# Will this change to a Trainium2 kernel pass its check?

The kernel runs 3 model parts in a row (amd135, samvit, qwen05) on the 8 cores of one Trainium2 chip. It is written with Tile and Bass and kept as a source tree under src/, which a build step joins into one file. The check builds it, runs it in the instruction-level simulator with the race detector on, and compares the outputs with a reference. The source before the change passes.

## The change

~~~diff
--- a/src/amd135/feed.py
+++ b/src/amd135/feed.py
@@ -13,14 +13,18 @@
         k.nc.tensor.wait_ge(s.summed, i + 1)
         norm.flip_blocks(k, sb.xn, i, FLIP[i])
     norm.keep_warm(k, 3, 6)
+    def wide(n, i):
+        name, signal = (("gate", s.gate_done), ("up", s.up_done))[i]
+        c = slice(512 * n, 512 * n + 512)
+        mlp.expand(k, n, lambda b: w[f"{name}{b // 2}"][:, b % 2, c], EXPAND[n % 2][i], signal, n == 0 and i == 0)
     def both(n):
-        for i, (name, signal) in enumerate((("gate", s.gate_done), ("up", s.up_done))):
-            c = slice(512 * n, 512 * n + 512)
-            mlp.expand(k, n, lambda b: w[f"{name}{b // 2}"][:, b % 2, c], EXPAND[n % 2][i], signal, n == 0 and i == 0)
+        wide(n, 0)
+        wide(n, 1)
     def down(n):
         mlp.contract(k, n, w[f"down{n}"], n == PIECES - 1)
-    both(0)
-    both(1)
+    for i in range(2):
+        wide(0, i)
+        wide(1, i)
     mlp.flip_hid(k, 0)
     both(2)
     down(0)
--- a/src/schedule.py
+++ b/src/schedule.py
@@ -87,25 +87,27 @@
         prologue(k, now(a0, "k"), now(a0, "q v"))
         k.odd = nc.sync.partition_id() % 2
         stream.small(k, "masks", s.masks, consts.half_masks(k))
-        stream.start(k, "stream", now(a0, "o"))
+        stream.start(k, "stream", now(a0, "o gate0"))
         transformer(
             k, (lambda: amd_heads.run(k, 0, a0), lambda: amd_attend.run(k, 0), lambda: amd_feed.run(k, 0, a0, False)),
-            ([], behind(s.scored, 1, now(a0, "gate0 gate1 gate2 up0 up1")),
-             behind(s.joined, 2, now(a0, "up2 down0 down1 down2 down3")), now(a1, "k q v o gate0 gate1 gate2")),
+            ([], behind(s.scored, 1, now(a0, "gate1 gate2 up0 up1")),
+             behind(s.joined, 2, now(a0, "up2 down0 down1 down2 down3")), now(a1, "k q v o gate0")),
             after=lambda: later_tables(k),
         )
         transformer(
             k, (lambda: amd_heads.run(k, 1, a1), lambda: amd_attend.run(k, 1), lambda: amd_feed.run(k, 1, a1, True)),
-            ([], behind(s.scored, 13, now(a1, "up0 up1 up2 down0")),
-             behind(s.joined, 4, now(a1, "down1 down2 down3")), now(w, "k q v o up0 up1 up2")),
+            ([], behind(s.scored, 13, now(a1, "gate1 gate2 up0 up1")),
+             behind(s.joined, 4, now(a1, "up2 down0 down1 down2 down3")), now(w, "k q v")),
             waiting=lambda: later_columns(k),
         )
         stream.small(k, "cache", s.cached, qwen_loads.cache_keys(k))
+        stream.start(k, "stream", now(w, "o up0"))
         transformer(
-            k, (lambda: sam_heads.run(k, w), lambda: sam_attend.run(k), None), ([], behind(s.scored, 25, now(w, "up3 up4 up5 down0"))),
-            shared=[k.sb.gather], waiting=lambda: qwen_cache.run(k), beside=lambda cc: exchange.gather_rows(k, cc, exchange.SLOTS, k.sb.xb[:]), between=lambda: store(k, outs[0]),
+            k, (lambda: sam_heads.run(k, w), lambda: sam_attend.run(k), None), ([], behind(s.scored, 25, now(w, "up1 up2 up3"))),
+            shared=[k.sb.gather], waiting=lambda: qwen_cache.run(k), beside=lambda cc: exchange.gather_rows(k, cc, exchange.SLOTS, k.sb.xb[:]),
         )
-        decode(k, w, behind(s.joined, 6, now(w, "down1 down2 down3 down4 down5")))
+        store(k, outs[0])
+        decode(k, w, behind(s.joined, 6, now(w, "down0 up4 down1 up5 down2 down3 down4 down5")))
 def decode(k, sam, loads):
     nc, q = k.nc, open_plan(k)
     w = qwen_loads.pieces(k)
~~~

## Review

The change reorders the gate and up expansions in src/amd135/feed.py and moves weight loads in src/schedule.py. The question for this look is how src/schedule.py defines now, behind, transformer and decode, and where each load list is issued.

~~~text
$ cat -n src/schedule.py | sed -n '1,80p'
1	from types import SimpleNamespace
2	from concourse import mybir
3	from src.common import attention, consts, exchange, stream
4	from src.common.arena import open_arena
5	from src.common.signals import open_signals
6	from src.amd135 import attend as amd_attend
7	from src.amd135 import config as amd_config
8	from src.amd135 import feed as amd_feed
9	from src.amd135 import heads as amd_heads
10	from src.amd135 import loads as amd_loads
11	from src.samvit import attend as sam_attend
12	from src.samvit import config as sam_config
13	from src.samvit import feed as sam_feed
14	from src.samvit import heads as sam_heads
15	from src.samvit import loads as sam_loads
16	from src.qwen05 import attend as qwen_attend
17	from src.qwen05 import cache as qwen_cache
18	from src.qwen05 import feed as qwen_feed
19	from src.qwen05 import last as qwen_last
20	from src.qwen05 import loads as qwen_loads
21	from src.qwen05 import project as qwen_project
22	from src.qwen05.plan import open_plan
23	IN_ORDER = {mybir.EngineType.PE, mybir.EngineType.DVE, mybir.EngineType.SP, mybir.EngineType.Pool}
24	def gains_late(ins):
25	    sam = [(ins[f"samvit_{n}"][:], at) for n, at in (("g_a", sam_config.GAIN_A), ("b_a", sam_config.BIAS_A), ("g_m", sam_config.GAIN_M), ("b_m", sam_config.BIAS_M))]
26	    return [(src, at - 24) for src, at in sam + qwen_loads.vectors(ins)]
27	def prologue(k, first, rest):
28	    nc, sb, ins = k.nc, k.sb, k.ins
29	    nc.sync.dma_start(out=sb.xb[:], in_=ins["amd135_x"][:, :])
30	    consts.load_tables(k)
31	    for _, out, src in consts.gain_rows(sb.gains_raw, [(ins["amd135_g_a"][:, :], 0), (ins["amd135_g_m"][:, :], 12)]):
32	        nc.sync.dma_start(out=out, in_=src)
33	    stream.start(k, "stream", first)
34	    nc.sync.dma_start(out=sb.cos[:, 0, :], in_=ins["amd135_cos"][:, :])
35	    nc.sync.dma_start(out=sb.sin[:, 1, :], in_=ins["amd135_sin"][:, :])
36	    stream.start(k, "stream", rest)
37	    attention.prepare(k)
38	    nc.vector.memset(sb.ones_f[:], 1.0)
39	    nc.vector.memset(sb.gains_late[:], 0.0)
40	    nc.vector.tensor_copy(sb.x[:], sb.xb[:])
41	    consts.gains_to_columns(k, sb.gains_raw, 24, 0, 5)
42	    nc.scalar.copy(sb.cos[:, 1, :], sb.cos[:, 0, :])
43	    nc.scalar.mul(sb.sin[:, 0, :], sb.sin[:, 1, :], -1.0)
44	def later_tables(k):
45	    sb = k.sb
46	    late = consts.gain_rows(sb.gains_late, gains_late(k.ins)) + qwen_loads.turn_rows(k, sb.gains_late)
47	    stream.small(k, "late", k.s.late, late + sam_loads.bias_rows(k) + sam_loads.position_biases(k))
48	def later_columns(k):
49	    consts.gains_to_columns(k, k.sb.gains_late, 50, 24, 5)
50	    qwen_loads.turn_matrix(k)
51	    sam_loads.scale_positions(k)
52	def store(k, out):
53	    k.nc.sync.dma_start(out=out[:, :].rearrange("(r p) f -> p r f", r=8), in_=k.sb.gather[:])
54	def transformer(k, stages, loads, shared=(), beside=None, waiting=None, after=None, between=None):
55	    heads, attend, feed = stages
56	    with exchange.open_attention(k, shared) as cc:
57	        stream.start(k, "stream", loads[0])
58	        heads()
59	        exchange.send_heads(k, cc)
60	        if beside:
61	            beside(cc)
62	        if waiting:
63	            waiting()
64	        stream.start(k, "stream", loads[1])
65	        if after:
66	            after()
67	        attend()
68	        exchange.send_full_mix(k, cc)
69	        exchange.send_half_mix(k, cc)
70	    if between:
71	        between()
72	    if feed:
73	        stream.start(k, "stream", loads[2])
74	        feed()
75	        stream.start(k, "stream", loads[3])
76	def run(tc, ins, outs):
77	    nc = tc.nc
78	    arena = open_arena(nc)
79	    k = SimpleNamespace(tc=tc, nc=nc, ins=ins, outs=outs, arena=arena, sb=arena.sb, banks=arena.banks, whole=arena.whole, s=open_signals(tc))
80	    a0, a1, w = amd_loads.pieces(k, 0), amd_loads.pieces(k, 1), sam_loads.pieces(k)
~~~

Lines 66 to 75 show that between runs after the attention block and that loads[2] starts directly before feed and loads[3] after it, so with feed None the store keeps its place. How do now, behind and decode work in the rest of src/schedule.py?

~~~text
$ cat -n src/schedule.py | sed -n '80,159p'
80	    a0, a1, w = amd_loads.pieces(k, 0), amd_loads.pieces(k, 1), sam_loads.pieces(k)
81	    s = k.s
82	    def now(w, names):
83	        return [(w[n], None, 0) for n in names.split()]
84	    def behind(signal, count, loads):
85	        return [(loads[0][0], signal, count)] + loads[1:]
86	    with tc.manual_schedule(engines=IN_ORDER):
87	        prologue(k, now(a0, "k"), now(a0, "q v"))
88	        k.odd = nc.sync.partition_id() % 2
89	        stream.small(k, "masks", s.masks, consts.half_masks(k))
90	        stream.start(k, "stream", now(a0, "o"))
91	        transformer(
92	            k, (lambda: amd_heads.run(k, 0, a0), lambda: amd_attend.run(k, 0), lambda: amd_feed.run(k, 0, a0, False)),
93	            ([], behind(s.scored, 1, now(a0, "gate0 gate1 gate2 up0 up1")),
94	             behind(s.joined, 2, now(a0, "up2 down0 down1 down2 down3")), now(a1, "k q v o gate0 gate1 gate2")),
95	            after=lambda: later_tables(k),
96	        )
97	        transformer(
98	            k, (lambda: amd_heads.run(k, 1, a1), lambda: amd_attend.run(k, 1), lambda: amd_feed.run(k, 1, a1, True)),
99	            ([], behind(s.scored, 13, now(a1, "up0 up1 up2 down0")),
100	             behind(s.joined, 4, now(a1, "down1 down2 down3")), now(w, "k q v o up0 up1 up2")),
101	            waiting=lambda: later_columns(k),
102	        )
103	        stream.small(k, "cache", s.cached, qwen_loads.cache_keys(k))
104	        transformer(
105	            k, (lambda: sam_heads.run(k, w), lambda: sam_attend.run(k), None), ([], behind(s.scored, 25, now(w, "up3 up4 up5 down0"))),
106	            shared=[k.sb.gather], waiting=lambda: qwen_cache.run(k), beside=lambda cc: exchange.gather_rows(k, cc, exchange.SLOTS, k.sb.xb[:]), between=lambda: store(k, outs[0]),
107	        )
108	        decode(k, w, behind(s.joined, 6, now(w, "down1 down2 down3 down4 down5")))
109	def decode(k, sam, loads):
110	    nc, q = k.nc, open_plan(k)
111	    w = qwen_loads.pieces(k)
112	    with exchange.open_exchange(k, [q.rows_in, q.messages, q.parts, k.sb.gather], 4) as cc:
113	        for t in (q.q_blocks, q.tile_max):
114	            nc.gpsimd.memset(t[:], 0.0)
115	        stream.start(k, "stream", loads)
116	        sam_feed.run(k, sam)
117	        stream.start(k, "stream", [(w[n], None, 0) for n in ("qkv", "past_v")])
118	        for n in ("gate", "up"):
119	            nc.vector.memset(w[n][:, :, 608:640], 0.0)
120	        stream.start(k, "stream", [(w[n], None, 0) for n in ("o", "gate", "up", "down")])
121	        exchange.send(cc, 0, q.rows_in[:], k.sb.xb[1:32:2, :], "R (S b) f -> S b R f", q.rows_in[:])
122	        qwen_project.run(k, q, w)
123	        exchange.gather_rows(k, cc, 3, k.sb.xb[:])
124	        qwen_attend.run(k, q, w)
125	        exchange.send(cc, 1, q.messages[:].rearrange("p r a n -> p r (a n)"), q.message[:].rearrange("p a n -> p (a n)"), "R p f -> S p R f", q.messages[:], repeat=True)
126	        qwen_feed.run(k, q, w)
127	        exchange.send(cc, 2, q.parts[:], q.part[:], "R p f -> S p R f", q.parts[:], repeat=True)
128	        stream.pause(k, "pause", k.s.q_dve, 30)
129	        store(k, k.outs[1])
130	        qwen_last.run(k, q)
131	    nc.sync.dma_start(out=k.outs[2][:, :], in_=q.y[:])
~~~

src/schedule.py lines 84 to 85 put a semaphore wait on the first piece of a list, and line 115 starts the moved pieces in decode. How does src/common/stream.py issue a list: which engine, which queue and what wait?

~~~text
$ cat -n src/common/stream.py | sed -n '1,39p'
1	from src.common.arena import ring_piece
2	class Piece:
3	    def __init__(self, k, name, place, offset, shape, loads):
4	        self.tensor = ring_piece(k.nc, k.arena, name, offset, shape)
5	        self.place = place
6	        self.loads = [(cut(self.tensor), src) for cut, src in loads]
7	    def __getitem__(self, index):
8	        return self.tensor[index]
9	def rows_of(src):
10	    return src.rearrange("(b p) n -> p b n", p=128)
11	def whole(t):
12	    return t[:]
13	def head_rows(src):
14	    heads = src.rearrange("(j t e) n -> e j t n", j=4, t=3)
15	    return [
16	        (lambda t: t[0:64, 0:4, :], heads[:, :, 0, :]), (lambda t: t[64:128, 0:4, :], heads[:, :, 2, :]),
17	        (lambda t: t[0:64, 4:6, :], heads[:, 0:4:2, 1, :]), (lambda t: t[64:128, 4:6, :], heads[:, 1:4:2, 1, :]),
18	    ]
19	def start(k, name, loads):
20	    nc, done = k.nc, {}
21	    if not loads:
22	        return
23	    with k.tc.tile_critical(name=name, done=done):
24	        for piece, signal, count in loads:
25	            if signal is not None:
26	                nc.sync.wait_ge(signal, count)
27	            sem = k.s.ring[piece.place]
28	            for out, src in piece.loads:
29	                nc.sync.dma_start(out=out, in_=src).then_inc(sem, 16)
30	            done[(sem, 16 * len(piece.loads))] = [piece[:]]
31	def small(k, name, signal, loads):
32	    nc = k.nc
33	    tensors = {id(t): t for t, _, _ in loads}
34	    with nc.allow_non_contiguous_dma(reason="small rows"), k.tc.tile_critical(name=name, done={(signal, 16 * len(loads)): [t[:] for t in tensors.values()]}):
35	        for _, out, src in loads:
36	            nc.sync.dma_start(out=out, in_=src).then_inc(signal, 16)
37	def pause(k, name, signal, count):
38	    with k.tc.tile_critical(name=name, done={}):
39	        k.nc.sync.wait_ge(signal, count)
~~~

The moved pieces come from amd_loads.pieces and sam_loads.pieces. Which arena bytes does src/amd135/loads.py give to each piece of the two AMD layers?

~~~text
$ cat -n src/amd135/loads.py | sed -n '1,17p'
1	from src.common.stream import Piece, head_rows, rows_of, whole
2	from src.amd135.config import PIECES
3	BLOCK = 9216
4	GATE, UP, DOWN = 4 * BLOCK, 4 * BLOCK + 24576, 4 * BLOCK + 49152
5	def pieces(k, layer):
6	    ins, w = k.ins, {}
7	    for i, n in enumerate("kqv"):
8	        w[n] = Piece(k, f"amd{layer}_{n}", i, BLOCK * i, [128, 6, 768], [(whole, rows_of(ins[f"amd135_w_{n}"][layer, :, :]))])
9	    w["o"] = Piece(k, f"amd{layer}_o", 3, BLOCK * 3, [128, 6, 768], head_rows(ins["amd135_w_o"][layer, :, :]))
10	    for name, place, at in (("gate", 4, GATE), ("up", 7, UP)):
11	        for i in range(3):
12	            rows = rows_of(ins[f"amd135_w_{name}"][layer, 256 * i : 256 * i + 256, :])
13	            w[f"{name}{i}"] = Piece(k, f"amd{layer}_{name}{i}", place + i, at + 8192 * i, [128, 2, 2048], [(whole, rows)])
14	    for n in range(PIECES):
15	        rows = rows_of(ins["amd135_w_down"][layer, 512 * n : 512 * n + 512, :])
16	        w[f"down{n}"] = Piece(k, f"amd{layer}_down{n}", 10 + n, DOWN + 6144 * n, [128, 4, 768], [(whole, rows)])
17	    return w
~~~

The SAM pieces o, up0 to up2, up4, up5, down0 and down1 change their place in the stream. Which arena bytes does src/samvit/loads.py give to each of them?

~~~text
$ cat -n src/samvit/loads.py | sed -n '1,37p'
1	from concourse import bass
2	from src.common.kinds import OP
3	from src.common.stream import Piece, head_rows, rows_of, whole
4	from src.samvit.config import PIECES, ROW_UP, ROWS
5	def pieces(k):
6	    ins, w = k.ins, {}
7	    for i, n in enumerate("kqv"):
8	        w[n] = Piece(k, f"sam_{n}", i, 9216 * i, [128, 6, 768], [(whole, rows_of(ins[f"samvit_w_{n}"][:, :]))])
9	    w["o"] = Piece(k, "sam_o", 3, 27648, [128, 6, 768], head_rows(ins["samvit_w_o"][:, :]))
10	    for n in range(PIECES):
11	        c = slice(512 * n, 512 * n + 512)
12	        w[f"up{n}"] = Piece(k, f"sam_up{n}", 4 + n, 36864 + 6144 * n, [128, 6, 512], [(whole, rows_of(ins["samvit_w_up"][:, c]))])
13	        w[f"down{n}"] = Piece(k, f"sam_down{n}", 10 + n, 73728 + 6144 * n, [128, 4, 768], [(whole, rows_of(ins["samvit_w_down"][c, :]))])
14	    return w
15	def bias_rows(k):
16	    ins, rows = k.ins, k.sb.rows
17	    out = [(rows, rows[p : p + 1, c : c + 768], ins[f"samvit_b_{name}"][:].unsqueeze(0)) for name, (p, c) in ROWS.items()]
18	    up = ins["samvit_b_up"][:].unsqueeze(0)
19	    for i, n in ((0, 4), (4, 2)):
20	        p, c = ROW_UP[i]
21	        out.append((rows, rows[p : p + 1, c : c + 512 * n], up[:, 512 * i : 512 * (i + n)]))
22	    return out
23	def position_biases(k):
24	    sb, src, out = k.sb, k.ins["samvit_pos_bias"], []
25	    def window(head, first, n):
26	        at = src[head, first]
27	        return bass.AP(at.tensor, at.offset, [[1, n], [1, 256]])
28	    for block in range(2):
29	        first = 896 - 128 * block
30	        out.append((sb.pos_full, sb.pos_full[:, block, :], window(bass.ds(k.odd * 2, 1), slice(first, first + 256), 128)))
31	        lo = 64 * (1 - block)
32	        first = 896 + lo - 64 * block
33	        out.append((sb.pos_half, sb.pos_half[lo : lo + 64, :], window(slice(1, 2), bass.ds(first - k.odd * 64, 256), 64)))
34	    return out
35	def scale_positions(k):
36	    for t in (k.sb.pos_full, k.sb.pos_half):
37	        k.nc.vector.tensor_scalar(t[:], t[:], 8.0, None, OP.mult)
~~~

The change makes src/amd135/feed.py run gate for pieces 0 and 1 before up for both. Which tiles, waits and counts do its other lines use, including EXPAND and the activation work?

~~~text
$ cat -n src/amd135/feed.py | sed -n '1,80p'
1	from src.common import attention, mlp, norm, outproj
2	from src.common.mlp import DOWN, EXPAND, FLIP
3	from src.amd135.config import EPS, GAIN_M, PIECES, WIDTH
4	def pe(k, w):
5	    s, sb = k.s, k.sb
6	    outproj.flip_full(k)
7	    outproj.join(k, w["o"], (0, 1, 2, 3))
8	    norm.keep_warm(k, 8, 6)
9	    outproj.flip_half(k)
10	    outproj.join(k, w["o"], (4, 5), None)
11	    norm.keep_warm(k, 3, 6)
12	    for i in range(2):
13	        k.nc.tensor.wait_ge(s.summed, i + 1)
14	        norm.flip_blocks(k, sb.xn, i, FLIP[i])
15	    norm.keep_warm(k, 3, 6)
16	    def both(n):
17	        for i, (name, signal) in enumerate((("gate", s.gate_done), ("up", s.up_done))):
18	            c = slice(512 * n, 512 * n + 512)
19	            mlp.expand(k, n, lambda b: w[f"{name}{b // 2}"][:, b % 2, c], EXPAND[n % 2][i], signal, n == 0 and i == 0)
20	    def down(n):
21	        mlp.contract(k, n, w[f"down{n}"], n == PIECES - 1)
22	    both(0)
23	    both(1)
24	    mlp.flip_hid(k, 0)
25	    both(2)
26	    down(0)
27	    mlp.flip_hid(k, 1)
28	    both(3)
29	    mlp.flip_hid(k, 2)
30	    down(1)
31	    down(2)
32	    mlp.flip_hid(k, 3)
33	    down(3)
34	def act(k, st):
35	    nc, s, sb = k.nc, k.s, k.sb
36	    outproj.mix_operand(k, nc.scalar.copy, nc.scalar.wait_ge, 0)
37	    outproj.mix_operand(k, nc.scalar.copy, nc.scalar.wait_ge, 1)
38	    nc.scalar.wait_ge(s.widened, 2)
39	    norm.square(k, sb.x[:], sb.hid[:].rearrange("p a f -> p (a f)")[:, 0:768], st)
40	    nc.scalar.wait_ge(s.scaled, 1)
41	    for n in range(PIECES):
42	        mlp.bend_gate(k, n, st[:, 3:4])
43	        if n:
44	            mlp.hid_out(k, n - 1)
45	    mlp.hid_out(k, PIECES - 1)
46	def dve(k, st, gain, last):
47	    nc, s, sb = k.nc, k.s, k.sb
48	    outproj.add_residual(k, sb.xn, (0, 1), s.joined, 1, s.summed)
49	    for i in range(2):
50	        norm.gain_blocks(k, sb.hT2, gain, i, FLIP[i])
51	    outproj.add_residual(k, sb.x, (0, 1), s.joined, 1, s.widened)
52	    nc.vector.wait_ge(s.scaled, 1)
53	    for n in range(PIECES):
54	        mlp.gate_times_up(k, n, st[:, 4:5])
55	    outproj.add_residual(k, sb.xb, DOWN, s.down_done, 2 * PIECES - 1, s.next_in)
56	    if not last:
57	        outproj.add_residual(k, sb.x, DOWN, s.down_done, 2 * PIECES - 1, s.next_x)
58	def run(k, layer, w, last):
59	    s, sb, bank = k.s, k.sb, k.whole
60	    st, gain = sb.stats_m, sb.gains[:, GAIN_M[layer] : GAIN_M[layer] + 6]
61	    done = {
62	        (s.mix_flipped, 2): [sb.mixF[:], sb.mixH[:]],
63	        (s.mix_ready, 2): [],
64	        (s.joined, 2): [sb.mixT[:], w["o"][:]],
65	        (s.summed, 2): [], (s.widened, 2): [], (s.cleared, 1): [sb.kq[:]],
66	        (s.squared, 1): [], (s.scaled, 1): [sb.minus_half[:]], (s.pool_step, 3): [],
67	        (s.flipped, 2): [sb.xn[:]],
68	        (s.operand, 2): [sb.gains[:]],
69	        (s.gate_done, PIECES): [w[f"gate{i}"][:] for i in range(3)],
70	        (s.up_done, PIECES): [w[f"up{i}"][:] for i in range(3)] + [sb.hT2[:]],
71	        (s.bent, PIECES): [], (s.bent_twice, PIECES): [],
72	        (s.hid_done, PIECES): [sb.gated[:], st[:], bank[0], bank[2]],
73	        (s.hid_flipped, PIECES): [sb.hid[:], sb.tables[:]],
74	        (s.hid_ready, PIECES): [bank[4], bank[5]],
75	        (s.down_done, 2 * PIECES): [w[f"down{n}"][:] for n in range(PIECES)] + [sb.hidT[:]],
76	        (s.next_in, 2): [sb.x[:], sb.xb[:], bank[6], bank[7]],
77	    }
78	    if not last:
79	        done[(s.next_x, 2)] = [sb.x[:], bank[6], bank[7]]
80	    with k.tc.tile_critical(name=f"amd{layer}_feed", done=done):
~~~

The feed code calls expand, contract and flip_hid in src/common/mlp.py. Which banks do they write, and which semaphores do they wait for and increment?

~~~text
$ cat -n src/common/mlp.py | sed -n '1,61p'
1	from src.common.kinds import ACT, BF, OP
2	EXPAND, FLIP, DOWN = ((2, 3), (0, 1)), (4, 5), (6, 7)
3	def expand(k, n, rhs, bank, signal, first_waits, row=None):
4	    nc, sb, s = k.nc, k.sb, k.s
5	    if n == 1:
6	        nc.tensor.wait_ge(s.widened, 2)
7	    if n >= 2:
8	        nc.tensor.wait_ge(s.hid_done, n - 1)
9	    for b in range(6):
10	        if first_waits and b in (0, 3):
11	            nc.tensor.wait_ge(s.operand, 1 + b // 3)
12	        last = nc.tensor.matmul(k.banks[bank], lhsT=sb.hT2[:, b, :], rhs=rhs(b), start=b == 0, stop=b == 5 and row is None)
13	    if row is not None:
14	        p, c = row
15	        last = nc.tensor.matmul(k.banks[bank], lhsT=sb.ones[p : p + 1, :], rhs=sb.rows[p : p + 1, c : c + 512], start=False, stop=True)
16	    last.then_inc(signal, 1)
17	def flip_hid(k, n):
18	    nc, sb, s = k.nc, k.sb, k.s
19	    nc.tensor.wait_ge(s.hid_done, n + 1)
20	    if n >= 2:
21	        nc.tensor.wait_ge(s.hid_ready, n - 1)
22	    ps = k.banks[FLIP[n % 2]][:, 0:256].bitcast(BF)
23	    for b in range(4):
24	        last = nc.tensor.transpose(ps[:, b * 128 : b * 128 + 128], sb.hid[:, n % 2, b * 128 : b * 128 + 128], sb.ident)
25	    last.then_inc(s.hid_flipped, 1)
26	def contract(k, n, w, last_piece, row=None):
27	    nc, sb, s = k.nc, k.sb, k.s
28	    nc.tensor.wait_ge(s.hid_ready, n + 1)
29	    for i, bank in enumerate(DOWN):
30	        c = slice(i * 384, i * 384 + 384)
31	        for b in range(4):
32	            last = nc.tensor.matmul(
33	                k.banks[bank][:, 0:384], lhsT=sb.hidT[:, n % 3, b, :], rhs=w[:, b, c],
34	                start=n == 0 and b == 0, stop=last_piece and b == 3 and row is None,
35	            )
36	        if last_piece and row is not None:
37	            p, at = row
38	            last = nc.tensor.matmul(k.banks[bank][:, 0:384], lhsT=sb.ones[p : p + 1, :], rhs=sb.rows[p : p + 1, at + c.start : at + c.stop], start=False, stop=True)
39	        last.then_inc(s.down_done, 1)
40	def bend_gate(k, n, half_scale):
41	    nc, sb, s = k.nc, k.sb, k.s
42	    nc.scalar.wait_ge(s.gate_done, n + 1)
43	    if n >= 2:
44	        nc.scalar.wait_ge(s.hid_done, n - 1)
45	    nc.scalar.activation(sb.gated[:, n % 2, :], k.banks[EXPAND[n % 2][0]], ACT.Tanh, scale=half_scale).then_inc(s.bent, 1)
46	def hid_out(k, n):
47	    nc, sb, s = k.nc, k.sb, k.s
48	    nc.scalar.wait_ge(s.hid_flipped, n + 1)
49	    ps = k.banks[FLIP[n % 2]][:, 0:256].bitcast(BF)
50	    nc.scalar.copy(sb.hidT[:, n % 3].rearrange("p b t -> p (b t)"), ps).then_inc(s.hid_ready, 1)
51	def gate_times_up(k, n, half_square):
52	    nc, sb, s = k.nc, k.sb, k.s
53	    g, u = (k.banks[b] for b in EXPAND[n % 2])
54	    t = sb.gated[:, n % 2, :]
55	    nc.vector.wait_ge(s.bent, n + 1)
56	    nc.vector.scalar_tensor_tensor(t, t, 1.0, g, OP.add, OP.mult).then_inc(s.bent_twice, 1)
57	    nc.vector.wait_ge(s.bent_twice, n + 1)
58	    nc.vector.wait_ge(s.up_done, n + 1)
59	    if n >= 2:
60	        nc.vector.wait_ge(s.hid_flipped, n - 1)
61	    nc.vector.scalar_tensor_tensor(sb.hid[:, n % 2, :], t, half_square, u, OP.mult, OP.mult).then_inc(s.hid_done, 1)
~~~

src/amd135/loads.py lines 7 to 16 and src/samvit/loads.py lines 7 to 13 give overlapping bytes and shared places, so hazards are early overwrites of ring bytes and shared ring semaphores. The PE order moves a widened wait earlier. The absolute counts in behind depend on who increments scored and joined. Which lines of src/ name these two semaphores, the widened one or the ring semaphores?

~~~text
$ grep -rnE '\.(scored|joined|widened|ring)\b|ring_piece|tile_critical' src
src/qwen05/last.py:10:    with k.tc.tile_critical(name="last", done=done):
src/qwen05/feed.py:10:    with k.tc.tile_critical(name="share", done=done):
src/qwen05/project.py:71:    with k.tc.tile_critical(name="project", done=done):
src/qwen05/cache.py:9:    with k.tc.tile_critical(name="cache", done=done):
src/qwen05/attend.py:95:    with k.tc.tile_critical(name="cached", done=done):
src/samvit/feed.py:44:    outproj.add_residual(k, sb.x, (0, 1), s.joined, 1, s.widened)
src/samvit/feed.py:45:    nc.vector.wait_ge(s.widened, 2)
src/samvit/feed.py:62:        (s.joined, 2): [sb.mixT[:], w["o"][:]],
src/samvit/feed.py:63:        (s.widened, 2): [],
src/samvit/feed.py:75:    with k.tc.tile_critical(name="sam_feed", done=done):
src/samvit/attend.py:29:    with k.tc.tile_critical(name="sam_attend", done=done):
src/samvit/heads.py:13:    with k.tc.tile_critical(name="sam_heads", done=done):
src/schedule.py:93:            ([], behind(s.scored, 1, now(a0, "gate0 gate1 gate2 up0 up1")),
src/schedule.py:94:             behind(s.joined, 2, now(a0, "up2 down0 down1 down2 down3")), now(a1, "k q v o gate0 gate1 gate2")),
src/schedule.py:99:            ([], behind(s.scored, 13, now(a1, "up0 up1 up2 down0")),
src/schedule.py:100:             behind(s.joined, 4, now(a1, "down1 down2 down3")), now(w, "k q v o up0 up1 up2")),
src/schedule.py:105:            k, (lambda: sam_heads.run(k, w), lambda: sam_attend.run(k), None), ([], behind(s.scored, 25, now(w, "up3 up4 up5 down0"))),
src/schedule.py:108:        decode(k, w, behind(s.joined, 6, now(w, "down1 down2 down3 down4 down5")))
src/common/arena.py:75:def ring_piece(nc, arena, name, offset, shape, kind=BF):
src/common/stream.py:1:from src.common.arena import ring_piece
src/common/stream.py:4:        self.tensor = ring_piece(k.nc, k.arena, name, offset, shape)
src/common/stream.py:23:    with k.tc.tile_critical(name=name, done=done):
src/common/stream.py:27:            sem = k.s.ring[piece.place]
src/common/stream.py:34:    with nc.allow_non_contiguous_dma(reason="small rows"), k.tc.tile_critical(name=name, done={(signal, 16 * len(loads)): [t[:] for t in tensors.values()]}):
src/common/stream.py:38:    with k.tc.tile_critical(name=name, done={}):
src/common/mlp.py:6:        nc.tensor.wait_ge(s.widened, 2)
src/common/signals.py:12:    s.ring = [tc.alloc_semaphore(f"ring{i}") for i in range(RING)]
src/common/outproj.py:35:            last.then_inc(s.joined, 1)
src/common/attention.py:26:    last.then_inc(s.scored, 1)
src/common/attention.py:29:    nc.vector.wait_ge(s.scored, i + 1)
src/common/attention.py:127:        (s.scored, 12): [],
src/amd135/feed.py:38:    nc.scalar.wait_ge(s.widened, 2)
src/amd135/feed.py:48:    outproj.add_residual(k, sb.xn, (0, 1), s.joined, 1, s.summed)
src/amd135/feed.py:51:    outproj.add_residual(k, sb.x, (0, 1), s.joined, 1, s.widened)
src/amd135/feed.py:64:        (s.joined, 2): [sb.mixT[:], w["o"][:]],
src/amd135/feed.py:65:        (s.summed, 2): [], (s.widened, 2): [], (s.cleared, 1): [sb.kq[:]],
src/amd135/feed.py:80:    with k.tc.tile_critical(name=f"amd{layer}_feed", done=done):
src/amd135/attend.py:33:    with k.tc.tile_critical(name=f"amd{layer}_attend", done=done):
src/amd135/heads.py:11:    with k.tc.tile_critical(name=f"amd{layer}_heads", done=done):
src/build.py:196:        out += LOADED[name].joined()
~~~

The new SAM order down0, up4, down1, up5 sits behind joined 6, so the order in which the SAM feed needs the pieces decides whether it can block. What do src/samvit/feed.py lines 1 to 79 show?

~~~text
$ cat -n src/samvit/feed.py | sed -n '1,79p'
1	from src.common import mlp, norm, outproj
2	from src.common.kinds import ACT, BF
3	from src.common.mlp import DOWN, EXPAND, FLIP
4	from src.samvit.config import BIAS_M, EPS, GAIN_M, PIECES, ROW_UP, ROWS
5	def pe(k, w):
6	    s, sb = k.s, k.sb
7	    outproj.flip_full(k)
8	    outproj.join(k, w["o"], (0, 1, 2, 3))
9	    norm.keep_warm(k, 8, 6)
10	    outproj.flip_half(k)
11	    outproj.join(k, w["o"], (4, 5), ROWS["o"])
12	    norm.keep_warm(k, 12, 6)
13	    for i in range(2):
14	        k.nc.tensor.wait_ge(s.centered, i + 1)
15	        norm.flip_blocks(k, sb.xn, i, FLIP[i])
16	    def up(n):
17	        mlp.expand(k, n, lambda b: w[f"up{n}"][:, b, :], EXPAND[n % 2][0], s.up_done, n == 0, ROW_UP[n])
18	    def down(n):
19	        mlp.contract(k, n, w[f"down{n}"], n == PIECES - 1, ROWS["down"])
20	    up(0)
21	    up(1)
22	    for n in range(3):
23	        mlp.flip_hid(k, n)
24	        up(n + 2)
25	        down(n)
26	    mlp.flip_hid(k, 3)
27	    up(5)
28	    mlp.flip_hid(k, 4)
29	    down(3)
30	    down(4)
31	    mlp.flip_hid(k, 5)
32	    down(5)
33	def act(k):
34	    nc, s, sb = k.nc, k.s, k.sb
35	    outproj.mix_operand(k, nc.scalar.copy, nc.scalar.wait_ge, 0)
36	    outproj.mix_operand(k, nc.scalar.copy, nc.scalar.wait_ge, 1)
37	    for n in range(PIECES):
38	        nc.scalar.wait_ge(s.up_done, n + 1)
39	        if n >= 2:
40	            nc.scalar.wait_ge(s.hid_flipped, n - 1)
41	        nc.scalar.activation(sb.hid[:, n % 2, :], k.banks[EXPAND[n % 2][0]], ACT.Gelu_apprx_tanh).then_inc(s.hid_done, 1)
42	def dve(k, st, gain, bias):
43	    nc, s, sb = k.nc, k.s, k.sb
44	    outproj.add_residual(k, sb.x, (0, 1), s.joined, 1, s.widened)
45	    nc.vector.wait_ge(s.widened, 2)
46	    norm.moments(k, sb.x, st)
47	    norm.center(k, sb.x, sb.xn, st)
48	    for i in range(2):
49	        norm.gain_bias_blocks(k, sb.hT2, gain, bias, i, FLIP[i])
50	    for n in range(PIECES):
51	        nc.vector.wait_ge(s.hid_flipped, n + 1)
52	        ps = k.banks[FLIP[n % 2]][:, 0:256].bitcast(BF)
53	        nc.vector.tensor_copy(sb.hidT[:, n % 3].rearrange("p b t -> p (b t)"), ps).then_inc(s.hid_ready, 1)
54	    outproj.add_residual(k, sb.xb, DOWN, s.down_done, 2 * PIECES - 1, s.next_in)
55	def run(k, w):
56	    s, sb, bank = k.s, k.sb, k.whole
57	    st = sb.stats_m
58	    gain, bias = (sb.gains[:, c : c + 6] for c in (GAIN_M, BIAS_M))
59	    done = {
60	        (s.mix_flipped, 2): [sb.mixF[:], sb.mixH[:]],
61	        (s.mix_ready, 2): [],
62	        (s.joined, 2): [sb.mixT[:], w["o"][:]],
63	        (s.widened, 2): [],
64	        (s.aggregated, 2): [], (s.squared, 1): [], (s.scaled, 1): [sb.minus_half[:]], (s.pool_step, 1): [],
65	        (s.centered, 2): [st[:]],
66	        (s.flipped, 2): [sb.xn[:]],
67	        (s.operand, 2): [sb.gains[:]],
68	        (s.up_done, PIECES): [w[f"up{n}"][:] for n in range(PIECES)] + [sb.hT2[:]],
69	        (s.hid_done, PIECES): [bank[0], bank[2]],
70	        (s.hid_flipped, PIECES): [sb.hid[:], sb.tables[:]],
71	        (s.hid_ready, PIECES): [bank[4], bank[5]],
72	        (s.down_done, 2 * PIECES): [w[f"down{n}"][:] for n in range(PIECES)] + [sb.hidT[:], sb.rows[:], sb.ones[:]],
73	        (s.next_in, 2): [sb.x[:], sb.xb[:], bank[6], bank[7]],
74	    }
75	    with k.tc.tile_critical(name="sam_feed", done=done):
76	        pe(k, w)
77	        act(k)
78	        norm.deviation_scale(k, st, EPS)
79	        dve(k, st, gain, bias)
~~~

The semaphore joined is incremented at src/common/outproj.py line 35. What does the whole file show about its banks, the add_residual reads and the waits that guard banks 0 and 1?

~~~text
$ cat -n src/common/outproj.py | sed -n '1,41p'
1	from src.common.kinds import BF, OP
2	def flip_full(k):
3	    nc, sb, s = k.nc, k.sb, k.s
4	    ps = k.banks[2][:, 0:256].bitcast(BF)
5	    flat = sb.mixF[:].rearrange("p r f -> p (r f)")
6	    for b in range(4):
7	        last = nc.tensor.transpose(ps[:, b * 128 : b * 128 + 128], flat[:, b * 128 : b * 128 + 128], sb.ident)
8	    last.then_inc(s.mix_flipped, 1)
9	def flip_half(k):
10	    nc, sb, s = k.nc, k.sb, k.s
11	    ps = k.banks[3][:, 0:128].bitcast(BF)
12	    for r in range(8):
13	        j, p = r // 2, r % 2
14	        rows, c = slice(64 * (j % 2), 64 * (j % 2) + 64), 128 * (j // 2) + 64 * p
15	        last = nc.tensor.transpose(ps[rows, c : c + 64], sb.mixH[:, r, :], sb.ident[0:64, 0:64])
16	    last.then_inc(s.mix_flipped, 1)
17	def mix_operand(k, copy, wait, part):
18	    sb, s = k.sb, k.s
19	    wait(s.mix_flipped, part + 1)
20	    lo, hi = ((0, 4), (4, 6))[part]
21	    ps = k.banks[2 + part][:, 0 : 64 * (hi - lo)].bitcast(BF)
22	    copy(sb.mixT[:, lo:hi, :].rearrange("p b t -> p (b t)"), ps).then_inc(s.mix_ready, 1)
23	def join(k, w, blocks, row=None):
24	    nc, sb, s = k.nc, k.sb, k.s
25	    nc.tensor.wait_ge(s.mix_ready, 1 if blocks[0] == 0 else 2)
26	    for n in range(2):
27	        c = slice(n * 384, n * 384 + 384)
28	        out = k.banks[n][:, 0:384]
29	        for b in blocks:
30	            last = nc.tensor.matmul(out, lhsT=sb.mixT[:, b, :], rhs=w[:, b, c], start=b == 0, stop=b == 5 and row is None)
31	        if blocks[-1] == 5:
32	            if row is not None:
33	                p, at = row
34	                last = nc.tensor.matmul(out, lhsT=sb.ones[p : p + 1, :], rhs=sb.rows[p : p + 1, at + c.start : at + c.stop], start=False, stop=True)
35	            last.then_inc(s.joined, 1)
36	def add_residual(k, out, banks, ready, first, signal):
37	    nc, x = k.nc, k.sb.x
38	    for i, bank in enumerate(banks):
39	        c = slice(384 * i, 384 * i + 384)
40	        nc.vector.wait_ge(ready, first + i)
41	        nc.vector.tensor_tensor(out[:, c], k.banks[bank][:, 0:384], x[:, c], OP.add).then_inc(signal, 1)
~~~

The done map of the attention section holds scored at line 127 of src/common/attention.py. Which tiles and counts does it list, and does it name any ring piece?

~~~text
$ cat -n src/common/attention.py | sed -n '76,142p'
76	def normalize(k, chunk, c, tiles):
77	    nc, sb, s = k.nc, k.sb, k.s
78	    sums = k.banks[MIX_BANKS[c % 2]][:, 0:260].rearrange("p (t f) -> p t f", f=65)
79	    inverse = sb.inverse[:, 4 * c : 4 * c + 4]
80	    nc.vector.wait_ge(s.mixed, tiles)
81	    nc.vector.reciprocal(inverse, sums[:, :, 64]).then_inc(s.inverted, 1)
82	    nc.vector.wait_ge(s.inverted, c + 1)
83	    for lo, hi, out in chunk.outs:
84	        last = nc.vector.tensor_tensor(out, sums[lo:hi, :, 0:64], inverse[lo:hi].unsqueeze(2).to_broadcast([hi - lo, 4, 64]), OP.mult)
85	    last.then_inc(s.normed, 1)
86	def placed(chunks):
87	    out = []
88	    for c, chunk in enumerate(chunks):
89	        out += [(chunk, c, len(out))] * len(chunk.keys)
90	    return out
91	def pe(k, chunks, order):
92	    of = placed(chunks)
93	    for step, i in order:
94	        if step == "s":
95	            score(k, chunks[i // 4].queries[i % 4], i)
96	        elif step == "r":
97	            maxima_to_rows(k, i)
98	        else:
99	            chunk, c, first = of[i]
100	            if step == "k":
101	                spread(k, chunk.keys[i - first], i, c)
102	            else:
103	                mix(k, chunk.keys[i - first], i, c, first)
104	def act(k, chunks, order):
105	    of = placed(chunks)
106	    for step, i in order:
107	        if step == "c":
108	            copy_rows(k, chunks[i], i)
109	        else:
110	            raise_up(k, of[i][0].keys[i - of[i][2]], i)
111	def dve(k, chunks, order):
112	    ends = [len(chunks[0].keys)]
113	    for chunk in chunks[1:]:
114	        ends.append(ends[-1] + len(chunk.keys))
115	    for step, i in order:
116	        if step == "t":
117	            find_max(k, chunks[i // 4].queries[i % 4], i)
118	        else:
119	            normalize(k, chunks[i], i, ends[i])
120	def clear_rows(k):
121	    k.nc.gpsimd.wait_ge(k.s.scaled, 1)
122	    k.nc.gpsimd.memset(k.sb.queries[64:65], 0.0).then_inc(k.s.cleared, 1)
123	def finished(k, chunks, constants):
124	    s, sb, bank = k.s, k.sb, k.whole
125	    n = sum(len(c.keys) for c in chunks)
126	    return {
127	        (s.scored, 12): [],
128	        (s.maxed, 12): [bank[0], bank[2]],
129	        (s.rowed, 3): [sb.negmax[:]],
130	        (s.row_copied, 3): [],
131	        (s.spread, n): [sb.kq[:], sb.tables[:], *(t[:] for t in constants)],
132	        (s.raised, n): [bank[4], bank[5]],
133	        (s.mixed, n): [sb.vals[:], sb.probs[:]],
134	        (s.inverted, 3): [],
135	        (s.normed, 2): [sb.mix_full[:]],
136	        (s.normed, 3): [sb.mix_half[:], sb.inverse[:], bank[6], bank[7]],
137	    }
138	def prepare(k):
139	    nc, sb = k.nc, k.sb
140	    nc.gpsimd.memset(sb.kq[64:128], 0.0)
141	    nc.gpsimd.memset(sb.kq[64:65, :, 0:256], 1.0)
142	    nc.vector.memset(sb.send_v[:, :, 64:130:65], 1.0)
~~~

src/common/attention.py lines 127 to 136 list twelve scored increments and no ring piece. With the places, counts, banks and SP order worked through, no hazard fires on the lines read. The question left is whether the run of the changed kernel agrees that it passes.

## Verdict

1. PE order. The change runs gate 0, gate 1, up 0, up 1. EXPAND gives banks 2, 0, 3, 1, so the banks are distinct. The first operand waits stay on gate 0. Gate 1 still waits for widened 2 (src/common/mlp.py line 6), which DVE reaches at src/amd135/feed.py line 51 without needing up. The counts of gate_done and up_done still rise with n. No deadlock or bank race follows.
2. Ring bytes. Early pieces overwrite old ones: sam_up0 at 36864 lies on amd1_gate0, and sam_up3 at 55296 lies on amd1_gate2. gate_done 4 (src/amd135/feed.py line 69) frees these gate pieces, and joined 2 (line 64) frees o. Each load is traced behind the earlier feed.
3. Ring semaphores. Each new list uses a place once, so no done key of src/common/stream.py line 30 is lost.
4. SP order weighs most. The lists behind joined 4 and 6 start before the feed, but the one weight piece that join reads is w["o"], and o is loaded earlier in both. up2 in layer 1 now copies layer 0's scheme. SAM's down0, up4 and up5 are used after join. Scored 13 and 25 follow twelve increments per section. The cache loads now start ahead of SAM's o and up0 instead of behind them, and store keeps its place behind the same gather.

Forecast: passes.

## The check

~~~text
tile_stack_amd135_samvit_qwen05.py: 31 modules, 1502 lines
Relative error of output 0 in the simulator: 6.249e-03
Relative error of output 1 in the simulator: 7.863e-03
Relative error of output 2 in the simulator: 8.457e-03
1 passed
~~~

## What the pass rests on

The verdict run printed 1 passed, with relative errors from 6.249e-03 to 8.457e-03, so the changed kernel passes. The widened wait in src/common/mlp.py lines 5 and 6 is now met right behind gate 0. Does taking it away make the race detector report bank 0?

The wait for widened 2 keeps the n equal to 1 expansion off banks 0 and 1 until DVE has added both joined halves to sb.x (src/amd135/feed.py line 51). The change puts gate 1, which writes bank 0, directly behind gate 0. The operand waits of gate 0 cover the DVE gain_blocks calls, which stand ahead of that addition, so they do not cover the later reads. Without the wait, the PE matmul into bank 0 and the DVE read of bank 0 are unordered, likely a data race in the first AMD feed.

~~~diff
--- a/src/common/mlp.py
+++ b/src/common/mlp.py
@@ -2,8 +2,6 @@
 EXPAND, FLIP, DOWN = ((2, 3), (0, 1)), (4, 5), (6, 7)
 def expand(k, n, rhs, bank, signal, first_waits, row=None):
     nc, sb, s = k.nc, k.sb, k.s
-    if n == 1:
-        nc.tensor.wait_ge(s.widened, 2)
     if n >= 2:
         nc.tensor.wait_ge(s.hid_done, n - 1)
     for b in range(6):
~~~

Data race: the build succeeds, then the race detector stops the run with a RaceCondition between the PE matmul of gate 1 in src/common/mlp.py and the DVE tensor_tensor of add_residual in src/common/outproj.py, on bank 0.

~~~text
tile_stack_amd135_samvit_qwen05.py: 31 modules, 1500 lines
E   concourse.bass_interp.WorkerRaceCondition: Worker process crashed during simulation: 1 (exit code 1), 2 (exit code 1), 3 (exit code 1), 4 (exit code 1), 5 (exit code 1), 6 (exit code 1), 7 (exit code 1), 8 (exit code 1)
E   Worker 1 raised bass_rust.PsumBankConflict: PSUM bank conflict (core 0): PE WRITE(banks01) and the earlier DVE READ(banks01) both use PSUM bank 0, partitions 0-31, and nothing orders them: the earlier instruction is DVE instruction #53 and engine PE is only synchronized with DVE instructions through #52. Two engines may not access one 2048-byte PSUM bank within the same 32-partition quadrant at the same time, reads included and whether or not their bytes overlap (here partitions 0-127 on DVE and 0-127 on PE): the bank is one single-ported RAM per partition and the hardware does not arbitrate. On trn2 the NEFF runs to completion and NRT reports TRAINIUM_NC_ERROR_TYPE_PSUM_COLLISION (NRT_EXEC_COMPLETED_WITH_ERR, code 1004), a colliding read can return corrupted data and a colliding Activation or DVE write is mostly dropped; measured for every pairing of a PE write, an Activation read or write and a DVE read or write in one block, clean across quadrants and across banks. Order the two with a semaphore wait, or put them on different banks. (neuron-cc's scheduler fences such pairs, in
E   Prior Instruction I-992 : DVE TensorTensor wait:S[joined]>=1 out=[dt.float32@timed_kernel/x_94_set:[[768, 128], [1, 384]]] in=[dt.float32@banks01_set:[[1024, 128], [1, 384]], dt.float32@timed_kernel/x_94_set:[[768, 128], [1, 384]]] op=AluOpType.add  update:S[widened]++1 layer=timed_kernel
E   Current Instruction I-844 :  PE Matmult out=[dt.float32@banks01_set:[[1024, 128], [1, 512]]] in=[dt.bfloat16@timed_kernel/amd0_gate0_142_set+512:[[4096, 128], [1, 512]], dt.bfloat16@timed_kernel/hT2_113_set:[[768, 128], [1, 128]]] start_tensor_calc=True stop_tensor_calc=False tile_size=(128, 128) tile_position=(0, 0)  layer=timed_kernel
E   Prior READ AP: PhysicalAccessPattern(ap=[[1024, 128], [1, 384]], offset=0, dtype=dt.float32, dynamic_ap_info=None, memref='banks01', memsetref='banks01_set', shape_register=None, bass_ap=None)
E   Current WRITE AP: PhysicalAccessPattern(ap=[[1024, 128], [1, 512]], offset=0, dtype=dt.float32, dynamic_ap_info=None, memref='banks01', memsetref='banks01_set', shape_register=None, bass_ap=None)
E   Prior Instruction Traceback:
E     File "test_sim_stack_amd135_samvit_qwen05.py", line 1161, in test_tile_stack_amd135_samvit_qwen05
E       _rtest()
E     File "test_sim_stack_amd135_samvit_qwen05.py", line 867, in test_tile_stack_amd135_samvit_qwen05
E       _ret = tile_stack_amd135_samvit_qwen05_kernel(tc, ins, outs)
E     File "src/main.py:16, in tile_stack_amd135_samvit_qwen05_kernel
E       schedule__run(tc, ins, outs)
E     File "src/schedule.py:91, in schedule__run
E       schedule__transformer(
E     File "src/schedule.py:74, in schedule__transformer
E       feed()
E     File "src/schedule.py:92, in <lambda>
E       k, (lambda: amd135_heads__run(k, 0, a0), lambda: amd135_attend__run(k, 0), lambda: amd135_feed__run(k, 0, a0, False)),
E     File "src/amd135/feed.py:89, in amd135_feed__run
E       amd135_feed__dve(k, st, gain, last)
E     File "src/amd135/feed.py:55, in amd135_feed__dve
E       common_outproj__add_residual(k, sb.x, (0, 1), s.joined, 1, s.widened)
E     File "src/common/outproj.py:41, in common_outproj__add_residual
E       nc.vector.tensor_tensor(out[:, c], k.banks[bank][:, 0:384], x[:, c], common_kinds__OP.add).then_inc(signal, 1)
E   Current Instruction Traceback:
E     File "test_sim_stack_amd135_samvit_qwen05.py", line 1161, in test_tile_stack_amd135_samvit_qwen05
E       _rtest()
E     File "test_sim_stack_amd135_samvit_qwen05.py", line 867, in test_tile_stack_amd135_samvit_qwen05
E       _ret = tile_stack_amd135_samvit_qwen05_kernel(tc, ins, outs)
E     File "src/main.py:16, in tile_stack_amd135_samvit_qwen05_kernel
E       schedule__run(tc, ins, outs)
E     File "src/schedule.py:91, in schedule__run
E       schedule__transformer(
E     File "src/schedule.py:74, in schedule__transformer
E       feed()
E     File "src/schedule.py:92, in <lambda>
E       k, (lambda: amd135_heads__run(k, 0, a0), lambda: amd135_attend__run(k, 0), lambda: amd135_feed__run(k, 0, a0, False)),
E     File "src/amd135/feed.py:85, in amd135_feed__run
E       amd135_feed__pe(k, w)
...
E       common_mlp__expand(k, n, lambda b: w[f"{name}{b // 2}"][:, b % 2, c], common_mlp__EXPAND[n % 2][i], signal, n == 0 and i == 0)
E     File "src/common/mlp.py:10, in common_mlp__expand
E       last = nc.tensor.matmul(k.banks[bank], lhsT=sb.hT2[:, b, :], rhs=rhs(b), start=b == 0, stop=b == 5 and row is None)
E   (The other workers' errors are in this exception's `raised`, and on stderr.)
1 failed
~~~

## Why

In the changed src/amd135/feed.py, PE runs gate 1 directly behind gate 0. Gate 1 writes bank 0, which join filled and DVE reads in add_residual. The wait for widened 2 in src/common/mlp.py, untouched by the change, keeps gate 1 behind both DVE additions into sb.x. With that wait the changed kernel passed; without it, worker 1 reported a PsumBankConflict on bank 0 between that DVE read and the PE matmul of gate 1 in the first AMD feed. The runs do not isolate the moved loads in src/schedule.py: no run removed their waits for scored or joined. To carry away: bank 0 was reused safely where gate 1 waited for widened 2, and the changed kernel failed without that wait, although gate 0's operand waits remained.

Read before the verdict: src/schedule.py:1-80, src/schedule.py:80-159, src/common/stream.py:1-39, src/amd135/loads.py:1-17, src/samvit/loads.py:1-37, src/amd135/feed.py:1-80, src/common/mlp.py:1-61, src/samvit/feed.py:1-79, src/common/outproj.py:1-41, src/common/attention.py:76-142.
